# Will this change to a Trainium2 kernel pass its check?

The kernel runs 3 model parts in a row (gemma, jetmoe, whisper) on the 8 cores of one Trainium2 chip. It is written with Tile and Bass and kept as a source tree under src/, which a build step joins into one file. The check builds it, runs it in the instruction-level simulator with the race detector on, and compares the outputs with a reference. The source before the change passes.

## The change

~~~diff
--- a/src/common/exchange.py
+++ b/src/common/exchange.py
@@ -93,9 +93,11 @@
     def root_arrived(self, buffers):
         for arm, rank in self.peers.arms():
             mask = self.peers.reach(arm, 0)[1]
-            for (read, sources), (_, own) in zip(self.to_root, self.at_root):
-                if rank or own:
-                    self.cc.wait_inc(read, mask.bit_count(), acquire_for_writing=sources, block_collective=True)
+            sent = [s for s, (_, own) in zip(self.to_root, self.at_root) if rank or own]
+            for lane in {id(lane): lane for lane, _ in sent}.values():
+                sources = [sources for other, sources in sent if other is lane]
+                count = len(sources) * mask.bit_count()
+                self.cc.wait_inc(lane, count, acquire_for_writing=sum(sources, []), block_collective=True)
             for arrived, own in () if rank else self.at_root:
                 self._wait_at_root(arrived, own, mask, buffers)
         self.at_root, self.to_root = [], []
--- a/src/jetmoe/combine.py
+++ b/src/jetmoe/combine.py
@@ -27,11 +27,11 @@
         copy(k.nc, name, k.mine[in_batch(g)[0]][:, cols], k.sums[b][:])
 def hand_on(k, i):
     spread_rows(k.ex, k.x_next, k.mine[i][0 : OWN // TB, :], batch_columns(i))
-def collect(k, i):
+def collect(k, i, b):
     cols, own = batch_columns(i), OWN // TB
-    def pieces(rank):
-        return [(k.y[ts(rank, own), b, cols], k.mine[i][ts(b, own), :]) for b in range(TB)]
-    k.ex_root.root(pieces, [k.y[:]], own=True, wait=False)
+    k.ex_root.root(
+        lambda rank: [(k.y[ts(rank, own), b, cols], k.mine[i][ts(b, own), :])], [k.y[:]], own=True, wait=False
+    )
 def store(k, b):
     for _, rank in k.net.peers.arms([SP]):
         if not rank:
--- a/src/jetmoe/order.py
+++ b/src/jetmoe/order.py
@@ -121,10 +121,9 @@
     with k.tc.If(flag > 0):
         recompute_dense(k)
 def open_root(k):
-    k.ex_root = Exchange(k.net, [k.y[:]], sends=len(BATCHES), lanes=len(BATCHES), stream="root")
-def collect_rows(k):
-    for i in range(len(BATCHES)):
-        collect(k, i)
+    k.ex_root = Exchange(k.net, [k.y[:]], sends=len(BATCHES) * TB, lanes=len(BATCHES), stream="root")
+def collections(k):
+    return [lambda i=i, b=b: collect(k, i, b) for b in range(TB) for i in range(len(BATCHES))]
 def collected(k):
     k.ex_root.root_arrived([k.y[:]])
     return [lambda _, b=b: store(k, b) for b in range(TB)]
--- a/src/schedule.py
+++ b/src/schedule.py
@@ -13,7 +13,6 @@
         jetmoe_to_whisper(j, w)
         whisper.self_attention(w)
         whisper.self_output(w)
-        jetmoe.collect_rows(j)
         whisper.cross_attention(w)
         whisper.cross_mixing(w)
         whisper.cross_output(w, stores=lambda: jetmoe.collected(j))
@@ -53,4 +52,5 @@
     jetmoe.fallback(j)
     whisper.connect(w, jetmoe.handed(j))
     jetmoe.open_root(j)
+    w.drips += jetmoe.collections(j)
 
--- a/src/whisper/order.py
+++ b/src/whisper/order.py
@@ -26,6 +26,10 @@
         super().__init__(program, "whisper", Space(program.arena, "whisper", WHISPER, WHISPER_BANKS))
         self.mark = {}
         self.oT = None
+        self.drips = []
+def drip(k, n=1):
+    for _ in range(min(n, len(k.drips))):
+        k.drips.pop(0)()
 def prepare(k):
     k.remote = remote_tiles(k)
     load_early(k)
@@ -65,6 +69,7 @@
     more_constants(k)
     evacuate_qk(k)
     swap_c(k)
+    drip(k)
     project_qkv(k, 2)
     self_transposes(k)
     run("M0 T21")
@@ -79,6 +84,7 @@
     warm(1, 0)
     self_mix(k, (0, 1))
     gather_mixO(k)
+    drip(k)
     run("T40")
     self_transposes_c(k)
     run("K30")
@@ -89,6 +95,7 @@
     warm(1, 4)
     self_mix(k, (2,))
     gather_mixC(k)
+    drip(k, 2)
 def self_output(k):
     run = k.background.run
     row_tables(k)
@@ -97,6 +104,7 @@
     k.background.settle()
     k.res1 = residual(k, k.xb, 4, 0, "res1")
     o_projection(k, lambda: run("T41 M2"), lambda: run("norms"))
+    drip(k)
     run("K40 T50 T51 K41 K50 K51 M4 v_bias")
     fold_cq(k)
 def value(k, f, load=2):
@@ -109,24 +117,29 @@
     swap_k(k, 0, 4)
     spread_cq(k)
     swap_k(k, 4, 6)
+    drip(k, 2)
     bg.loads += k.stream.one_by_one(late_weights(k))
     run("V00 V01", load=2)
     cross_q(k)
     run("V10 V11", load=2)
     swap_cq(k)
+    drip(k)
     cross_q_tiles(k)
     bg.settle()
     k.kv_banks[:] = KV_BANKS_BESIDE_SCORES
     k.res2 = residual(k, k.x1f, 5, 2, "res2", more=6)
     swap_v(k, 0, 2)
+    drip(k, 2)
     cross_scores(k, 0)
     cross_qc_tile(k)
     cross_softmax(k, 0)
     value(k, 2)
+    drip(k)
     cross_scores(k, 1)
     cross_softmax(k, 1)
     k.nc.scalar.preload_act_table_set("gelu_apprx_tanh_and_others")
     value(k, 3)
+    drip(k)
     value(k, 4, load=0)
     cross_norm(k, 0)
     value(k, 5, load=0)
@@ -148,6 +161,7 @@
     fold_up(k, (0, 1, 2))
     co_projection(k, lambda: warm(2, 3))
     fold_up(k, (3, 4))
+    assert not k.drips
     k.background.loads += stores()
     k.background.load_rest(k.mark["x2s"])
     final_residual(k)
~~~

## Review

The diff rewrites root_arrived in src/common/exchange.py so that one wait per lane covers several sends. This look, taken from that hunk, asks how root, at_root, to_root, the lanes and the send budget are set up, and which semaphore each send and each wait uses.

~~~text
$ cat -n src/common/exchange.py | sed -n '1,80p'
1	import concourse.bass as bass
2	from concourse.kernels.custom_comms import collective
3	from src.common.base import ALL, ALU
4	from src.common.peers import Peers
5	RING = 51
6	EVERY_ENGINE = 16
7	class Net:
8	    def __init__(self, tc):
9	        self.tc, self.nc, self.peers, self.opened = tc, tc.nc, Peers(tc), 0
10	    def block(self, buffers, slots, stream):
11	        n = slots if self.opened else RING
12	        self.opened += 1
13	        return self.tc.collective(replica_groups=ALL, shared_outs=list(buffers), sems=n, stream=stream)
14	class Exchange:
15	    def __init__(self, net, buffers, sends, lanes, stream=None, tally=False):
16	        self.tc, self.nc, self.peers = net.tc, net.nc, net.peers
17	        self.block = net.block(buffers, sends + lanes, stream)
18	        self.cc = self.block.__enter__()
19	        slots = list(self.cc.sems)[-(sends + lanes) :]
20	        self.arrivals, self.lanes, self.tally = slots[:sends], slots[sends:], tally
21	        self.unread = []
22	        self.to_root = []
23	        self.at_root = []
24	    def _lane(self, wanted=True):
25	        if not wanted:
26	            return None
27	        lane = self.lanes.pop(0)
28	        self.lanes.append(lane)
29	        while not self.tally and any(u[0] is lane for u in self.unread):
30	            self._settle_oldest()
31	        return lane
32	    def _close(self):
33	        if self.block is not None:
34	            self.block.__exit__(None, None, None)
35	            self.block = None
36	    def _sent(self, lane, count, sources):
37	        self._close()
38	        if lane is not None:
39	            self.unread.append((lane, count, sources))
40	    @property
41	    def last_send(self):
42	        return self.cc.last_trigger
43	    def everyone(self, dst, src, announce=True, lane=True, **pattern):
44	        arrived, lane = self.arrivals.pop(0), self._lane(lane)
45	        how = {} if lane is None else {"local_sem": lane}
46	        inc = self.cc.remote_dma_broadcast_einops(dst, src, remote_sem=arrived, **how, **pattern)
47	        self._sent(lane, self.nc.gpsimd.remote_dma_broadcast_local_sem_inc, [src])
48	        if announce:
49	            self.announce((arrived, inc, [dst]))
50	        return arrived, inc, [dst]
51	    def scatter(self, dst, src, pattern, **how):
52	        return self.everyone(dst, src, rearrange=pattern, **how)
53	    def gather(self, dst, src):
54	        free = " ".join("abcd"[: len(src.shape) - 1])
55	        return self.everyone(dst, src, repeat=f"R p {free} -> S p R {free}")
56	    def announce(self, arrival):
57	        sem, inc, buffers = arrival
58	        self.cc.wait_inc(sem, inc, acquire=buffers)
59	    def _transfer(self, to, mask, pieces, arrived):
60	        pieces = [([src], [bass.Dst(dst, rid=to.rid, pnc=to.pnc, write_sem=arrived.sem)]) for dst, src in pieces]
61	        return bass.RemoteDMATransfer(dma_engine_mask=mask, pieces=pieces, alu_op=bass.HOSTGEN_ALU_COPY)
62	    def pair(self, moves):
63	        arrived, lane = self.arrivals.pop(0), self._lane()
64	        share = EVERY_ENGINE // len(moves(0))
65	        for arm, rank in self.peers.arms():
66	            transfers = []
67	            for n, (flip, pieces) in enumerate(moves(rank % 2)):
68	                to, mask = self.peers.reach(arm, rank ^ flip)
69	                mine = sum(1 << e for e in range(n * share, (n + 1) * share))
70	                assert mask & mine == mine, (arm.logical, mask)
71	                transfers.append(self._transfer(to, mine, pieces, arrived))
72	            self.cc.remote_dma_fused(transfers, local_sem=lane)
73	        every = [piece for parity in range(2) for _, pieces in moves(parity) for piece in pieces]
74	        self._sent(lane, EVERY_ENGINE, [src for _, src in every])
75	        self.announce((arrived, EVERY_ENGINE, [dst for dst, _ in every]))
76	    def root(self, pieces, buffers, lane=True, own=False, wait=True):
77	        arrived, lane = self.arrivals.pop(0), self._lane(lane)
78	        if lane is not None:
79	            self.to_root.append((lane, [src for _, src in pieces(0)]))
80	        for arm, rank in self.peers.arms():
~~~

Lines 14-79 partly answered the question: each root takes one arrival semaphore and, unless called with lane=False, rotates a lane, and to_root then records (lane, sources), bypassing unread, so the _lane check at 29 never settles root sends; the increments of both sides are not yet shown. What do root's arms, root_arrived and _wait_at_root do with the lane, the mask and the count?

~~~text
$ cat -n src/common/exchange.py | sed -n '76,150p'
76	    def root(self, pieces, buffers, lane=True, own=False, wait=True):
77	        arrived, lane = self.arrivals.pop(0), self._lane(lane)
78	        if lane is not None:
79	            self.to_root.append((lane, [src for _, src in pieces(0)]))
80	        for arm, rank in self.peers.arms():
81	            to, mask = self.peers.reach(arm, 0)
82	            if rank or own:
83	                how = {} if lane is None else {"local_sem": lane}
84	                self.cc.remote_dma_fused([self._transfer(to, mask, pieces(rank), arrived)], **how)
85	            if not rank and wait:
86	                self._wait_at_root(arrived, own, mask, buffers)
87	        self._close()
88	        if not wait:
89	            self.at_root.append((arrived, own))
90	    def _wait_at_root(self, arrived, own, mask, buffers):
91	        increments = self.peers.root_increments + own * mask.bit_count()
92	        self.cc.wait_inc(arrived, increments, acquire=list(buffers))
93	    def root_arrived(self, buffers):
94	        for arm, rank in self.peers.arms():
95	            mask = self.peers.reach(arm, 0)[1]
96	            for (read, sources), (_, own) in zip(self.to_root, self.at_root):
97	                if rank or own:
98	                    self.cc.wait_inc(read, mask.bit_count(), acquire_for_writing=sources, block_collective=True)
99	            for arrived, own in () if rank else self.at_root:
100	                self._wait_at_root(arrived, own, mask, buffers)
101	        self.at_root, self.to_root = [], []
102	    def _settle_oldest(self):
103	        lane, count, sources = self.unread.pop(0)
104	        self.cc.wait_inc(lane, count, acquire_for_writing=sources, block_collective=True)
105	    def release(self, tile):
106	        while any(src.tensor.name == tile[:].tensor.name for u in self.unread for src in u[2]):
107	            self._settle_oldest()
108	    def settle(self):
109	        if self.tally and self.unread:
110	            sources = [src for u in self.unread for src in u[2]]
111	            self.unread = [(self.unread[0][0], sum(u[1] for u in self.unread), sources)]
112	        while self.unread:
113	            self._settle_oldest()
114	def sum_over_cores(tc, part, total):
115	    collective(tc, "AllReduce", ALU.add, ALL, ins=[part], outs=[total])
116	def gather_over_cores(tc, part, every):
117	    collective(tc, "AllGather", ALU.bypass, ALL, ins=[part], outs=[every])
~~~

Lines 76-101 answered: a root send with a lane increments it locally, an arm with rank or own set waits for its mask bits per recorded send, and rank 0 announces a wait for root_increments plus own bits on the semaphore of each arrival. From the diff's names: where are BATCHES, TB, mine, ex_root, root_increments, reach, arms and k.y defined and used in src?

~~~text
$ grep -rnE '\bBATCHES =|\bTB\b.*=|\.mine\b|ex_root|root_increments|def (reach|arms)\b|\.y\b|collect(ed|_rows|ions)?\(|in_batch' src
src/jetmoe/dispatch.py:34:            start=b == 0 and j % PER_BANK == 0, stop=b == TB - 1, skip_group_check=True,
src/jetmoe/down.py:7:    BATCHES, COMPLETE, DOWN, GROUPS, in_batch, N_GROUPS, N_PIECES, NF, PER_BANK, SEND_BEHIND, SPENT_FROM, WIN,
src/jetmoe/down.py:66:    i, at = in_batch(g)
src/jetmoe/config.py:3:TB = T // P
src/jetmoe/config.py:29:BATCHES = ((0,), (1,), (2, 3))
src/jetmoe/config.py:49:def in_batch(g):
src/jetmoe/fallback.py:43:        self.mine = tile("hid", "mine", [P, E], F32)
src/jetmoe/fallback.py:56:    dve.tensor_tensor(s.mine[:], s.gates[:], k.is_mine[:], ALU.mult)
src/jetmoe/fallback.py:57:    dve.tensor_reduce(s.weight[:], s.mine[:], AX.X, ALU.add)
src/jetmoe/fallback.py:117:    for i, mine in enumerate(k.mine):
src/jetmoe/order.py:124:    k.ex_root = Exchange(k.net, [k.y[:]], sends=len(BATCHES), lanes=len(BATCHES), stream="root")
src/jetmoe/order.py:125:def collect_rows(k):
src/jetmoe/order.py:127:        collect(k, i)
src/jetmoe/order.py:128:def collected(k):
src/jetmoe/order.py:129:    k.ex_root.root_arrived([k.y[:]])
src/jetmoe/plan.py:24:    lay("keep", hs=(2, [P, FSL]), s_send=[P, TB, DSL], wsd=[P, FSJ, DSL])
src/jetmoe/plan.py:31:    k.mine = [
src/jetmoe/combine.py:6:from src.jetmoe.config import batch_columns, BATCHES, GROUPS, in_batch, OWN, TB
src/jetmoe/combine.py:11:    width, (_, at) = GROUPS[g][1] * P // len(SUM_BANKS[g]), in_batch(g)
src/jetmoe/combine.py:15:    at = batch_columns(in_batch(g)[0]).start
src/jetmoe/combine.py:21:    rows = k.y_recv[in_batch(g)[0]]
src/jetmoe/combine.py:27:        copy(k.nc, name, k.mine[in_batch(g)[0]][:, cols], k.sums[b][:])
src/jetmoe/combine.py:29:    spread_rows(k.ex, k.x_next, k.mine[i][0 : OWN // TB, :], batch_columns(i))
src/jetmoe/combine.py:30:def collect(k, i):
src/jetmoe/combine.py:33:        return [(k.y[ts(rank, own), b, cols], k.mine[i][ts(b, own), :]) for b in range(TB)]
src/jetmoe/combine.py:34:    k.ex_root.root(pieces, [k.y[:]], own=True, wait=False)
src/jetmoe/combine.py:38:            k.stream.store([(k.out[ts(b, P), :], k.y[:, b, :])])
src/schedule.py:16:        jetmoe.collect_rows(j)
src/schedule.py:19:        whisper.cross_output(w, stores=lambda: jetmoe.collected(j))
src/common/peers.py:14:        (self.root_increments,) = sums
src/common/peers.py:15:    def arms(self, engines=(POOL,)):
src/common/peers.py:29:    def reach(self, arm, rank):
src/common/exchange.py:91:        increments = self.peers.root_increments + own * mask.bit_count()
~~~

The grep answered in part: BATCHES has three entries, TB is T // P, arms default to POOL, and k.mine is laid out in src/jetmoe/plan.py from 31; the values of T and OWN were not shown. From the reach and arms hits: does the mask or root_increments depend on the arm, so that 4 sends per lane add up as counted?

~~~text
$ cat -n src/common/peers.py | sed -n '1,60p'
1	from concourse.libnrt import ArmIdentity
2	from concourse.replica_groups import get_dma_mask_from_physical
3	from src.common.base import N_CORES, POOL
4	ARMS = 128
5	class Peers:
6	    def __init__(self, tc):
7	        self.tc = tc
8	        self.cores = [ArmIdentity(i, n=ARMS) for i in range(ARMS)]
9	        self.by_logical = {core.logical: core for core in self.cores}
10	        sums = {
11	            sum(self.reach(self.by_logical[chip + r], 0)[1].bit_count() for r in range(1, N_CORES))
12	            for chip in range(0, ARMS, N_CORES)
13	        }
14	        (self.root_increments,) = sums
15	    def arms(self, engines=(POOL,)):
16	        for arm in self.tc.SwitchCoreId(list(engines), n=ARMS):
17	            yield arm, arm.logical % N_CORES
18	    def registers(self, engine, queue, values):
19	        nc = self.tc.nc
20	        regs = {name: nc.alloc_register(engine=engine, name="core_" + name) for name in values}
21	        for _, rank in self.arms([engine]):
22	            for name, value in values.items():
23	                queue.reg_mov(regs[name], value(rank))
24	        most = {name: max(value(r) for r in range(N_CORES)) for name, value in values.items()}
25	        return {
26	            name: nc.snap(reg, engines=[engine], donate=True, min_val=0, max_val=most[name])
27	            for name, reg in regs.items()
28	        }
29	    def reach(self, arm, rank):
30	        to = self.by_logical[arm.logical - arm.logical % N_CORES + rank].pa
31	        return to, get_dma_mask_from_physical(arm.pa.phys, to.phys)
~~~

This look follows the diff's k.ex_root and its one-per-lane waits, and the block call on line 13 of src/common/exchange.py. Where do the libraries define the collective block, wait_inc, remote_dma_fused and the acquire_for_writing and block_collective arguments that the new waits pass?

~~~text
$ grep -rnE 'def (wait_inc|remote_dma_fused|collective|_?reset|last_trigger)\b|acquire_for_writing|block_collective|HOSTGEN_ALU_COPY' lib/concourse
(library or docs, not printed)
~~~

The look at src/common/peers.py showed that reach derives the mask from the arm and root_increments is one sum for ranks 1 to N_CORES-1, so a lane count of sends times mask bits is what one wait of mask bits per send would add up to in one arm. The grep pointed to lib/concourse/tile.py lines 607-802 for wait_inc. What rules bind several sends that share one slot before one executing wait?

~~~text
$ cat -n lib/concourse/tile.py | sed -n '624,703p'
(library or docs, not printed)
~~~

Lines 643-657 of lib/concourse/tile.py ask, for a local_sem= slot, that each point-to-point send be announced with as many increments as its masks together name engines, and that Pool execute a wait covering all sends of the slot ahead of the next REBASE. The block now takes 12 + 3 slots if TB is 4, and ring slots may be shared across streams. Which other Exchange or block openings and collectives take ring slots, and with how many sends and lanes?

~~~text
$ grep -rnE 'Exchange\(|\.block\(|sum_over_cores\(|gather_over_cores\(|sends=|settle\(\)|tc\.If|^(T|P|OWN|N_CORES|SENDS|LANES|N_PIECES|N_GROUPS)\b.*=|def batch_columns' src
src/jetmoe/config.py:2:T = 512
src/jetmoe/config.py:13:OWN = T // N_CORES
src/jetmoe/config.py:22:N_PIECES = ND * F // PIECE
src/jetmoe/config.py:28:N_GROUPS = len(GROUPS)
src/jetmoe/config.py:44:def batch_columns(i):
src/jetmoe/fallback.py:50:    gather_over_cores(k.tc, own[:, :], every[:, :])
src/jetmoe/fallback.py:111:    sum_over_cores(tc, part[:, :], total[:, :])
src/jetmoe/order.py:76:    k.ex = Exchange(k.net, remote, sends=3 + len(BATCHES) + 2, lanes=len(BATCHES) + 1)
src/jetmoe/order.py:118:    k.ex.settle()
src/jetmoe/order.py:121:    with k.tc.If(flag > 0):
src/jetmoe/order.py:124:    k.ex_root = Exchange(k.net, [k.y[:]], sends=len(BATCHES), lanes=len(BATCHES), stream="root")
src/jetmoe/routed.py:15:            w = self.weights.block(j * NF + f)
src/whisper/config.py:2:T = 96
src/whisper/order.py:43:    k.ex = Exchange(k.net, [tile[:] for tile in k.remote], sends=20, lanes=1, tally=True)
src/whisper/order.py:46:    k.background.settle()
src/whisper/order.py:48:    k.ex.settle()
src/whisper/order.py:50:    k.background.settle()
src/whisper/order.py:97:    k.background.settle()
src/whisper/order.py:104:    k.background.settle()
src/whisper/order.py:108:    bg.settle()
src/whisper/order.py:118:    bg.settle()
src/whisper/order.py:157:    k.ex.settle()
src/gemma/config.py:2:T = 512
src/gemma/order.py:28:    k.ex = Exchange(k.net, [tile[:] for tile in early], sends=24, lanes=6, stream="early")
src/gemma/order.py:115:    k.ex.settle()
src/gemma/order.py:116:    k.ex_hid = Exchange(k.net, [tile[:] for tile in k.hid.values()], sends=12, lanes=5, stream="hid")
src/gemma/order.py:147:    k.ex_out = Exchange(k.net, [tile[:] for tile in (*k.y_all, k.rows["z"], k.zg_all)], sends=9, lanes=9, stream="out")
src/gemma/order.py:157:            k.ex_hid.settle()
src/gemma/order.py:158:            k.ex.settle()
src/gemma/order.py:174:    k.ex_out.settle()
src/common/base.py:8:P = 128
src/common/base.py:9:N_CORES = 8
src/common/steps.py:25:            self.settle()
src/common/exchange.py:17:        self.block = net.block(buffers, sends + lanes, stream)
src/common/exchange.py:114:def sum_over_cores(tc, part, total):
src/common/exchange.py:116:def gather_over_cores(tc, part, every):
~~~

The diff's src/schedule.py hunks remove collect_rows between self_output and cross_attention and add the drips after open_root; the hunks show only a few lines around them. What order do the whisper stages, the fallback and open_root have, and what lies between the first drip and collected?

~~~text
$ cat -n src/schedule.py | sed -n '1,60p'
1	from src.common.steps import run
2	from src.gemma import order as gemma
3	from src.jetmoe import order as jetmoe
4	from src.whisper import order as whisper
5	def run_layers(program):
6	    with program.tc.manual_schedule():
7	        g, j, w = gemma.Gemma(program), jetmoe.Jetmoe(program), whisper.Whisper(program)
8	        gemma.attention(g)
9	        gemma.first_group(g)
10	        gemma_to_jetmoe(g, j)
11	        jetmoe.before_routed(j)
12	        jetmoe.routed(j)
13	        jetmoe_to_whisper(j, w)
14	        whisper.self_attention(w)
15	        whisper.self_output(w)
16	        jetmoe.collect_rows(j)
17	        whisper.cross_attention(w)
18	        whisper.cross_mixing(w)
19	        whisper.cross_output(w, stores=lambda: jetmoe.collected(j))
20	def gemma_to_jetmoe(g, j):
21	    mlp, tail = gemma.other_groups(g), gemma.output(g, first=jetmoe.D)
22	    run(mlp, 1)
23	    jetmoe.begin(j)
24	    run(mlp)
25	    run(tail, 1)
26	    jetmoe.prefetch(j, after=g.hidden_sent)
27	    jetmoe.receive(j, gemma.handed(g))
28	    for t in range(3):
29	        run(tail, 1)
30	        if t == 0:
31	            jetmoe.load_routed(j, 1)
32	        jetmoe.route(j, t)
33	    gemma.store(g, 0)
34	    gemma.store(g, 1)
35	    run(tail, 1)
36	    jetmoe.tile_ahead(j, 0, between=lambda: run(tail, 1))
37	    jetmoe.tile_ahead(j, 1)
38	    run(tail, 1)
39	    jetmoe.load_routed(j, 2, after=g.last_finished)
40	    jetmoe.last_tiles(j)
41	    run(tail)
42	    jetmoe.connect(j)
43	    gemma.store(g, 2)
44	    gemma.store(g, 3)
45	    jetmoe.load_routed(j, 3)
46	def jetmoe_to_whisper(j, w):
47	    head, tail = whisper.prepare(w), jetmoe.combine(j)
48	    run(head, 1)
49	    run(tail, 1)
50	    head.send(j.rows_sent)
51	    run(tail)
52	    run(head)
53	    jetmoe.fallback(j)
54	    whisper.connect(w, jetmoe.handed(j))
55	    jetmoe.open_root(j)
~~~

Openings are 24+6, 12+5, 9+9, 3+3+2+3+1, 20+1 and root, now 3*4+3 against 3+3 as T is 512; T // 128 gives TB 4. Open hazards: ring slots shared, memory of k.y written by peers during self_attention, k.mine read later, REBASE. From the grep's plan.py hit: where do k.y and k.mine lie, beside which tiles?

~~~text
$ cat -n src/jetmoe/plan.py | sed -n '1,70p'
1	from functools import partial
2	from src.common.base import F32, N_CORES, P
3	from src.common.sections import Signals
4	from src.common.stream import Ring
5	from src.jetmoe.config import (
6	    batch_width, BATCHES, CAP, D, DSL, E, FSJ, FSL, N_BANKS, N_GROUPS, ND, NEXT_D, NF, OWN, PIECE, RING, STRIDE, T,
7	    TB,
8	)
9	MINE1 = 16384
10	KEEP_JUNK = 16384
11	def place_tiles(k):
12	    lay, batches = partial(k.space.lay, k), range(len(BATCHES))
13	    lay("xT", xT=[P, ND, T])
14	    lay("ws", ws=[P, 2, ND, FSL])
15	    k.free("xT", "ws")
16	    lay("x", F32, sg=[P, NF, CAP])
17	    k.free("x")
18	    lay("x", y=[P, TB, D])
19	    lay("xT", hid=[P, NF, CAP], yw=[P, ND, 2, N_CORES, 16])
20	    k.y_send = [k.tile("ws", f"y_send{i}", [P, 2, batch_width(i)]) for i in batches]
21	    lay("rows", hT=[P, ND, CAP], hsT=[P, 2, T], hs_last=[P, FSL])
22	    lay("keep", sx=[P, D])
23	    lay("keep", F32, sg_s=[P, FSL], sg_last=[P, FSL])
24	    lay("keep", hs=(2, [P, FSL]), s_send=[P, TB, DSL], wsd=[P, FSJ, DSL])
25	    k.junk = k.tile("keep", "junk", [P, D], at=KEEP_JUNK)
26	    lay("early", gates=[P, TB, E])
27	    k.ring = Ring(k.tc, [k.tile("ring", f"ring{i}", [P, PIECE]) for i in range(RING)])
28	    lay("hs_all", hs_all=[P, FSJ, T])
29	    lay("next", x_next=[P, NEXT_D])
30	    k.y_recv = [k.tile("recv", f"y_recv{i}", [P, 2, batch_width(i)]) for i in batches]
31	    k.mine = [
32	        k.tile(region, f"mine{i}", [OWN, batch_width(i)], at=at)
33	        for i, (region, at) in enumerate((("mine0", 0), ("x", MINE1), ("mine2", 0)))
34	    ]
35	    k.ps = [k.bank(i, [P, 512]) for i in range(N_BANKS)]
36	    k.pipe, k.sums = Pipeline(k), {}
37	def block_place(bank, slot):
38	    return bank[:, slot * STRIDE : slot * STRIDE + CAP]
39	def bank_view(bank, n, at=0, width=CAP):
40	    return bank[:, 0 : n * STRIDE].rearrange("p (a s) -> p a s", s=STRIDE)[:, :, at : at + width]
41	class Pipeline(Signals):
42	    def __init__(self, k):
43	        super().__init__()
44	        alloc = k.tc.alloc_semaphore
45	        for name in ("blocks", "gated", "upped", "filled", "taken"):
46	            setattr(self, name, alloc(name))
47	        for name in ("full", "cut", "turned"):
48	            setattr(self, name, [alloc(f"{name}{g}") for g in range(N_GROUPS)])
49	        steps = k.sections.listed("step", 5 + N_GROUPS)
50	        self.started, self.tile3, self.summed, self.sent, self.spent, *self.rows = steps
~~~

The block call printed in src/common/exchange.py passes sems=n, and the library page spoke of ring slots that streams may share. Where does lib/concourse/tile.py hand out the slots of the ring?

~~~text
$ grep -rnE 'ring slot|ring_pos|_ring|next_slot|% len\(|kept semaphore|sems: int' lib/concourse/tile.py
(library or docs, not printed)
~~~

k.y and mine1 share region x, with mine1 at byte 16384; mine0 and mine2 have regions of their own. The grep pointed to lib/concourse/tile.py 2124-2128, where a block's start advances modulo the ring. From lay and Space: which offsets have x, mine0 and mine2, and which whisper regions lie on them while the peers now write y earlier?

~~~text
$ grep -rnE 'mine0|mine2|^(WHISPER|JETMOE|D|F32|SECTIONS|REGIONS)\b|Space\(|class Space|\bx=|"x":|\("x"' src
src/jetmoe/config.py:4:D = 2048
src/jetmoe/fallback.py:35:        tile = Space(k.program.arena, "dense", DENSE, {}).tile
src/jetmoe/fallback.py:37:        self.x, self.h, self.junk = (tile("x", n, [P, D]) for n in ("x", "h", "junk"))
src/jetmoe/fallback.py:38:        self.act = tile("x", "act", [P, 2 * P], F32)
src/jetmoe/fallback.py:39:        self.rows = [tile("x", f"rows{i}", [P, 512], F32) for i in range(2)]
src/jetmoe/order.py:26:        super().__init__(program, "jetmoe", Space(program.arena, "jetmoe", JETMOE, {}))
src/jetmoe/plan.py:16:    lay("x", F32, sg=[P, NF, CAP])
src/jetmoe/plan.py:17:    k.free("x")
src/jetmoe/plan.py:18:    lay("x", y=[P, TB, D])
src/jetmoe/plan.py:33:        for i, (region, at) in enumerate((("mine0", 0), ("x", MINE1), ("mine2", 0)))
src/whisper/config.py:3:D = 1280
src/whisper/order.py:26:        super().__init__(program, "whisper", Space(program.arena, "whisper", WHISPER, WHISPER_BANKS))
src/gemma/config.py:4:D = 2304
src/gemma/order.py:23:        super().__init__(program, "gemma", Space(program.arena, "gemma", GEMMA, GEMMA_BANKS))
src/gemma/plan.py:6:    lay("hid0", x=(NT, [P, D]))
src/common/arena.py:24:class Space:
src/common/plan.py:17:JETMOE = {
src/common/plan.py:20:    "mine2": (105472, 1024),
src/common/plan.py:21:    "mine0": (159744, 1536),
src/common/plan.py:27:    "x": (162176, 18432),
src/common/plan.py:32:DENSE = {"w": (110592, 24576), "hid": (143232, 11264), "x": (188416, 19712)}
src/common/plan.py:33:WHISPER = {
src/common/plan.py:41:    "x": (208128, 2560),
src/common/plan.py:69:check_apart([JETMOE[r] for r in ("mine0", "mine2")], [*DENSE.values(), *(WHISPER[r] for r in WHISPER)])
~~~

The grep answered: JETMOE x starts at byte 162176 and is 18432 long, and src/common/plan.py line 69 checks that mine0 and mine2 lie apart from every WHISPER region. It did not print the other WHISPER rows. Does any WHISPER or DENSE region fall inside 162176 to 180608, where y and mine1 live?

~~~text
$ cat -n src/common/plan.py | sed -n '1,80p'
1	from src.common.arena import check_apart
2	CONST = (210688, 2304)
3	GEMMA = {
4	    "h2": (0, 18432),
5	    "hid0": (18432, 18432),
6	    "hid1": (36864, 18432),
7	    "hid2": (55296, 18432),
8	    "hid3": (73728, 18432),
9	    "wo": (92160, 9216),
10	    "wr": (101376, 9216),
11	    "w0": (110592, 24576),
12	    "w1": (135168, 24576),
13	    "w2": (159744, 24576),
14	    "keep": (184320, 26368),
15	}
16	GEMMA_Y = (162176, 18432)
17	JETMOE = {
18	    "ring": (0, 90112),
19	    "hs_all": (90112, 11264),
20	    "mine2": (105472, 1024),
21	    "mine0": (159744, 1536),
22	    "xT": (110592, 16384),
23	    "recv": (126976, 8192),
24	    "rows": (135168, 8064),
25	    "ws": (143232, 11264),
26	    "early": (154496, 5248),
27	    "x": (162176, 18432),
28	    "late": (180608, 3712),
29	    "keep": (184320, 23808),
30	    "next": (208128, 2560),
31	}
32	DENSE = {"w": (110592, 24576), "hid": (143232, 11264), "x": (188416, 19712)}
33	WHISPER = {
34	    "remote": (0, 32768),
35	    "first": (32768, 57344),
36	    "memT": (90112, 15360),
37	    "late": (106496, 28672),
38	    "early": (135168, 8064),
39	    "wide": (143232, 15744),
40	    "work": (180608, 27520),
41	    "x": (208128, 2560),
42	}
43	GEMMA_BANKS = {
44	    "xT": (0, 1, 6), "rot": 7, "k": 2, "v": 3, "q": (4, 5),
45	    "scores": 6, "turned": 1, "mix": 7,
46	    "gain": (7, 2), "y": (2, 3), "row_y": 1, "row_x": 1, "sum_y": 0, "sum_x": 6, "x1T": 0, "r2": 6,
47	    "w_gate": (4, 2), "w_up": (5, 3),
48	    "w_gate_piped": (0, 2, 4), "w_up_piped": (1, 3, 5),
49	    "y2": (6, 5), "row_z": (0, 0, 0, 1), "sum_z": (7, 7, 7, 0),
50	}
51	DOWN_BANKS = ((0, 3), (3, 3), (6, 3), (9, 3), (12, 2), (14, 2))
52	CUT_BANKS = ({"vector": 0, "scalar": 1}, {"vector": 2, "scalar": 3}, {"vector": 4}, {"scalar": 5})
53	TURN_BANKS = ((6, 7), (6, 7), (0, 1), (4, 5))
54	SUM_BANKS = ({"vector": 2, "scalar": 3}, {"vector": 6, "scalar": 7}, {"vector": 6}, {"scalar": 7})
55	WHISPER_BANKS = {
56	    "b_qkv": 2, "columns": 5,
57	    "x_own": 3, "hT": (7, 5), "qk": 6, "v": 7, "qk_turned": 5, "qkc_turned": 7,
58	    "self_scores": (6, 5, 7), "self_P": 6, "self_mix": 5,
59	    "project": (5, 6), "gram": 7,
60	    "memT": (0, 1),
61	    "cq_rows": 0, "cq_gb": 5, "cq": 7, "cq_turned": 7, "cqc": 5,
62	    "scores": (0, 3), "P": (0, 1, 3, 4), "norm": 0, "mix": 2, "mix_c": 5,
63	    "up_gb": 4, "x2_turned": 7, "up": (0, 1, 2, 3, 4), "ln3": 6, "down": (7, 5, 0), "reduce": 4,
64	}
65	KV_BANKS = [2, 3, 4]
66	KV_BANKS_BESIDE_SCORES = [6, 7]
67	check_apart([JETMOE[r] for r in ("ws", "early", "late")], [GEMMA[r] for r in ("hid0", "h2", "wo")])
68	check_apart([WHISPER[r] for r in ("first", "memT", "early")], [JETMOE[r] for r in ("recv", "ws", "keep")])
69	check_apart([JETMOE[r] for r in ("mine0", "mine2")], [*DENSE.values(), *(WHISPER[r] for r in WHISPER)])
70	check_apart([WHISPER[r] for r in ("remote", "first", "memT", "early")], DENSE.values())
71	check_apart([JETMOE["x"], JETMOE["next"]], [*DENSE.values(), *(WHISPER[r] for r in WHISPER if r != "x")])
72	assert GEMMA_Y == JETMOE["x"] and JETMOE["next"] == WHISPER["x"]
~~~

Those lines answered no: WHISPER work starts at 180608, wide ends at 158976 and DENSE hid ends at 154496, and lines 69 and 71 of src/common/plan.py check x, mine0 and mine2 apart. Memory is closed; ring slots shared with other blocks and a REBASE between the sends and the waits stay open. Does the changed kernel pass the check?

## Verdict

1. The change splits each of three root sends into four (b outer, batch inner), issues them as drips during whisper's attention stages, and merges the source-read waits per lane. The drips in the diff sum to 1+1+2+1+2+1+2+1+1 = 12 = 3 batches times TB 4, so the assert should hold.
2. Lane count: src/common/exchange.py 76-89 rotates three lanes, so lane i carries batch i four times. Root sends do not enter unread, so 24-31 add no wait. The old code waited mask bits per send; the new wait is 4 times mask bits, everything sent on that lane. tile.py 655-657 asks that Pool execute a wait covering all sends of a local_sem= slot ahead of the next REBASE. No partial count can be met by another send.
3. Arrivals: each of the 12 sends pops its own semaphore; rank 0 waits root_increments plus its own bits on each (90-92, 99-100). k.y is stored after these waits.
4. Memory: peers now write k.y during self_attention. src/common/plan.py 27 and 32-42 keep x (162176 to 180608) apart from whisper and DENSE; 69 and 71 check x, mine0 and mine2. Sources stay whole until root_arrived.
5. Open: the block takes 15 ring slots instead of 6 (tile.py 2124-2128 wraps), and slots of other blocks were not worked through to the end. This weighs most, but likely is covered by ready signals. REBASE: tc.If in jetmoe/order.py 121 likely stands in fallback, before open_root. Queue capacity was not read.
6. Likely outcome: passes.

Forecast: passes.

## The check

~~~text
tile_stack_gemma_jetmoe_whisper.py: 50 modules, 3090 lines
Relative error of output 0 in the simulator: 7.891e-03
Relative error of output 1 in the simulator: 8.938e-03
Relative error of output 2 in the simulator: 1.002e-02
1 passed
~~~

## What the pass rests on

The kernel passed, so the count of the merged lane wait stands as the likely main guard: four sends raise one lane before one wait. The earlier grep pointed to lib/concourse/open_sends.py line 656, on executed waits. Does the build compare the waited count with the sends on that slot, so that a smaller count is refused before any run?

~~~text
$ cat -n lib/concourse/open_sends.py | sed -n '600,672p'
(library or docs, not printed)
~~~

A wait below the total of a lane could be refused at the build or be reported by the race detector in the run. This look, from the race detector's name SemaphoreRace, asks where the libraries name it.

~~~text
$ grep -rnE 'SemaphoreRace|semaphore race' lib/concourse
(library or docs, not printed)
~~~

The new loop in src/common/exchange.py is known from the diff alone. This look asks whether the changed file holds the count line once.

~~~text
$ cat -n src/common/exchange.py | sed -n '90,106p'
90	    def _wait_at_root(self, arrived, own, mask, buffers):
91	        increments = self.peers.root_increments + own * mask.bit_count()
92	        self.cc.wait_inc(arrived, increments, acquire=list(buffers))
93	    def root_arrived(self, buffers):
94	        for arm, rank in self.peers.arms():
95	            mask = self.peers.reach(arm, 0)[1]
96	            sent = [s for s, (_, own) in zip(self.to_root, self.at_root) if rank or own]
97	            for lane in {id(lane): lane for lane, _ in sent}.values():
98	                sources = [sources for other, sources in sent if other is lane]
99	                count = len(sources) * mask.bit_count()
100	                self.cc.wait_inc(lane, count, acquire_for_writing=sum(sources, []), block_collective=True)
101	            for arrived, own in () if rank else self.at_root:
102	                self._wait_at_root(arrived, own, mask, buffers)
103	        self.at_root, self.to_root = [], []
104	    def _settle_oldest(self):
105	        lane, count, sources = self.unread.pop(0)
106	        self.cc.wait_inc(lane, count, acquire_for_writing=sources, block_collective=True)
~~~

open_sends.py 653-656 word a refusal of a ring reset that may come while a send counting on its own local_sem may still read the rings, where some path leaves GpSimd without a wait for the count; those lines compare no count. The changed file holds the count once, at line 99. The earlier grep pointed to lib/concourse/tile.py 727-802 for wait_inc: does it check the count it is given, or does it hand it on unchecked to the run?

~~~text
$ cat -n lib/concourse/tile.py | sed -n '745,824p'
(library or docs, not printed)
~~~

Race detector stubs were named in lib/concourse/race_detector.pyi. This look asks which conditions the pages give for a wait that several different increments can meet.

~~~text
$ grep -rnE 'different increments|unordered increment|SemaphoreRace|ambiguous|increments? (can|could|may) (meet|make)|make up the count' docs
(library or docs, not printed)
~~~

The lines of tile.py answered that wait_inc, for a slot and not a kept semaphore, hands its count to remote_wait_inc at 797-805 and showed no check of it; the docs grep showed no text on such a wait. Line 99 of src/common/exchange.py multiplies the count by the number of sends on the lane. What does the check report when that factor is taken away?

Line 99 makes each executed wait count every completion on its lane: four sends, each with one increment per engine of the mask. Without the factor the wait asks for one send's worth while four sends raise the same semaphore. Increments of different sends can then meet it, and no later wait covers the rest, so a source would count as read too early. The race detector should likely report SemaphoreRace on a lane in root_arrived; the outputs themselves need not change.

~~~diff
--- a/src/common/exchange.py
+++ b/src/common/exchange.py
@@ -96,7 +96,7 @@
             sent = [s for s, (_, own) in zip(self.to_root, self.at_root) if rank or own]
             for lane in {id(lane): lane for lane, _ in sent}.values():
                 sources = [sources for other, sources in sent if other is lane]
-                count = len(sources) * mask.bit_count()
+                count = mask.bit_count()
                 self.cc.wait_inc(lane, count, acquire_for_writing=sum(sources, []), block_collective=True)
             for arrived, own in () if rank else self.at_root:
                 self._wait_at_root(arrived, own, mask, buffers)
~~~

The build likely accepts the kernel and the simulated run likely stops with SemaphoreRace, naming a lane semaphore of the root block that several sends' completions raise and the Pool wait of line 100.

~~~text
tile_stack_gemma_jetmoe_whisper.py: 50 modules, 3090 lines
E   concourse.bass_interp.WorkerRaceCondition: Worker process crashed during simulation: 1 (exit code 1), 2 (exit code 1), 3 (exit code 1), 4 (exit code 1), 5 (exit code 1), 6 (exit code 1), 7 (exit code 1), 8 (exit code 1)
E   Worker 1 raised bass_rust.SemaphoreRace: Pool (I-11889) waits for semaphore $133 collective_32_88 >= 48, which can be met by Pool (I-8489) (incremented it to 48) and also by Pool (I-10667) (incremented it to 96): on hardware the wait may pass after either.
E   (The other workers' errors are in this exception's `raised`, and on stderr.)
1 failed
~~~

## Why

In src/common/exchange.py, each of the three root lanes now carries four sends. The changed root_arrived executes one wait per lane, for len(sources) * mask.bit_count(), four times the old wait for one send, and this kernel passed. With only the factor len(sources) removed from line 99, worker 1 raised SemaphoreRace: a Pool wait for collective_32_88 >= 48 could be met by the increment to 48 or by the one to 96. The runs do not isolate the arrival semaphores, the placement of y and mine, the ring slots or the earlier issue of the sends. In these kernels, lane waits that counted all completions of the root sends on their lane held, one send before the change and four after it, while waits that counted one send of four failed.

Read before the verdict: src/common/exchange.py:1-80, src/common/exchange.py:76-150, src/common/peers.py:1-60, lib/concourse/tile.py:624-703, src/schedule.py:1-60, src/jetmoe/plan.py:1-70, src/common/plan.py:1-80.
